# Will this change to a Trainium2 kernel pass its check?

The kernel runs 3 model parts in a row (w2v, aftf, olmo1) on the 8 cores of one Trainium2 chip. It is written with Tile and Bass and kept as a source tree under src/, which a build step joins into one file. The check builds it, runs it in the instruction-level simulator with the race detector on, and compares the outputs with a reference. The source before the change passes.

## The change

~~~diff
--- a/src/schedule.py
+++ b/src/schedule.py
@@ -91,7 +91,7 @@
         mlp.run(K, C, downs=range(4, 8))
         scatter(K, "p2_0_d1", "p2_0_s1")
         mlp.run(K, B, downs=(2, 3, 4))
-        finish.run(K, C, ("stg2", 2), olmo1_load.gate_up(K, "gate11") + olmo1_load.down(K, "dn00", "dn01"))
+        finish.run(K, C, ("stg2", 2), olmo1_load.gate_up(K, "gate11") + olmo1_load.down(K, "dn00"))
         olmo1_enter.run(K, a["y2"])
         mlp.run(K, B, downs=(5, 6))
         olmo1_enter.columns(K)
@@ -109,17 +109,18 @@
     names = ("p2_1_d0", "p2_1_d1", "p3_d0", "p3_d1", "y0_root", "y1_root1", "y2_root0", "y2_root1")
     with exchange.round_of(K, 8, *names):
         for q in range(4):
-            gateup.quarter(K, q, () if q else olmo1_load.down(K, "dn10", "dn11"))
+            gateup.quarter(K, q, () if q else olmo1_load.down(K, "dn01", "dn10", "dn11"))
         stores.store(K, *stores.stripe_moves(K, a["y0_root"], w2v.A.stripes), (K.outs[1][0:256, :], a["y1_root0"][:, :]))
         mlp.run(K, D, downs=range(8))
         scatter(K, "p2_1_d0", "p2_1_s0")
         scatter(K, "p2_1_d1", "p2_1_s1")
-        finish.run(K, B)
-        stores.send_stripes(K, a["y0_root"], w2v.B.stripes, a["yB"])
         for c in range(4):
             down.part(K, c)
             if c % 2:
                 scatter(K, f"p3_d{c // 2}", f"p3_s{c // 2}")
+            if c == 1:
+                finish.run(K, B)
+                stores.send_stripes(K, a["y0_root"], w2v.B.stripes, a["yB"])
         stores.store(K, *stores.stripe_moves(K, a["y0_root"], w2v.B.stripes))
         down.total(K, 0)
         stores.send_rows(K, a["y2_root0"], a["y3"][:, 0:1024])
~~~

## Review

The change moves the load of dn01 from one finish.run to gateup.quarter, and moves finish.run for B behind down.part 1. What does src/schedule.py show around these lines, before and after them?

~~~text
$ cat -n src/schedule.py | sed -n '60,139p'
60	        attend.steps(K, both, 5)
61	        pA()
62	        scatter(K, "mixB_d", "mixB_s")
63	        aftf_load.cast(K)
64	    with exchange.round_of(K, 5, "x1_d", "hB_d", "mix2_d", "h2_d0", "h2_d1"):
65	        finish.run(K, A, ("stg2", 0))
66	        enter.run(K, a["yA"])
67	        project.matmuls(K, B)
68	        project.columns(K, aftf_groups.ENTER)
69	        x1 = gather(K, "x1_d", "x1_s", later=True)
70	        project.norm(K, B)
71	        project.columns(K, B)
72	        x1()
73	        gather(K, "hB_d", "hB_s")
74	        near.flip(K)
75	        warm.run(K, 20)
76	        mix.run(K, aftf_load.late(K) + olmo1_load.gate_up(K, "up11"))
77	        scatter(K, "mix2_d", "mix2_s")
78	        mlp.run(K, B, (0, 1))
79	        project.matmuls(K, P, olmo1_load.gate_up(K, "up10", "gate10"))
80	        project.norm(K, P)
81	        mlp.run(K, B, (2,))
82	        for p in (C, D):
83	            project.columns(K, p)
84	            gather(K, p.hd, p.h)
85	        mlp.run(K, B, (3,), (0, 1))
86	        fold = olmo1_fold.Fold(K, 1)
87	        olmo1_fold.steps(K, fold, 8)
88	    with exchange.round_of(K, 7, "p2_0_d0", "p2_0_d1", "z3_d", "pB_d0", "pB_d1", "y0_root", "y1_root0"):
89	        mlp.run(K, C, range(4), range(4))
90	        scatter(K, "p2_0_d0", "p2_0_s0")
91	        mlp.run(K, C, downs=range(4, 8))
92	        scatter(K, "p2_0_d1", "p2_0_s1")
93	        mlp.run(K, B, downs=(2, 3, 4))
94	        finish.run(K, C, ("stg2", 2), olmo1_load.gate_up(K, "gate11") + olmo1_load.down(K, "dn00", "dn01"))
95	        olmo1_enter.run(K, a["y2"])
96	        mlp.run(K, B, downs=(5, 6))
97	        olmo1_enter.columns(K)
98	        z3 = gather(K, "z3_d", "z3_s", later=True)
99	        stores.send_stripes(K, a["y0_root"], w2v.A.stripes, a["yA"])
100	        stores.send_rows(K, a["y1_root0"], a["y2"][0:32, :])
101	        mlp.run(K, B, downs=(7,))
102	        mlp.run(K, D, range(4))
103	        down.residual(K)
104	        olmo1_fold.steps(K, fold)
105	        warm.run(K, 20)
106	        z3()
107	        scatter(K, "pB_d0", "pB_s0")
108	        scatter(K, "pB_d1", "pB_s1")
109	    names = ("p2_1_d0", "p2_1_d1", "p3_d0", "p3_d1", "y0_root", "y1_root1", "y2_root0", "y2_root1")
110	    with exchange.round_of(K, 8, *names):
111	        for q in range(4):
112	            gateup.quarter(K, q, () if q else olmo1_load.down(K, "dn10", "dn11"))
113	        stores.store(K, *stores.stripe_moves(K, a["y0_root"], w2v.A.stripes), (K.outs[1][0:256, :], a["y1_root0"][:, :]))
114	        mlp.run(K, D, downs=range(8))
115	        scatter(K, "p2_1_d0", "p2_1_s0")
116	        scatter(K, "p2_1_d1", "p2_1_s1")
117	        finish.run(K, B)
118	        stores.send_stripes(K, a["y0_root"], w2v.B.stripes, a["yB"])
119	        for c in range(4):
120	            down.part(K, c)
121	            if c % 2:
122	                scatter(K, f"p3_d{c // 2}", f"p3_s{c // 2}")
123	        stores.store(K, *stores.stripe_moves(K, a["y0_root"], w2v.B.stripes))
124	        down.total(K, 0)
125	        stores.send_rows(K, a["y2_root0"], a["y3"][:, 0:1024])
126	        finish.run(K, D)
127	        stores.send_rows(K, a["y1_root1"], a["y2"][32:64, :])
128	        stores.store(K, (K.outs[2][:, 0:1024], a["y2_root0"][:, :]))
129	        down.total(K, 1)
130	        stores.send_rows(K, a["y2_root1"], a["y3"][:, 1024:2048])
131	    stores.store(K, (K.outs[1][256:512, :], a["y1_root1"][:, :]))
132	    stores.store(K, (K.outs[2][:, 1024:2048], a["y2_root1"][:, :]))
133	def gather(K, dst, src, later=False):
134	    return exchange.gather(K, K.A[dst][:, :, :], K.A[src][:, :, :], later)
135	def scatter(K, dst, src, later=False):
136	    return exchange.scatter(K, K.A[dst][:, :, :], K.A[src][:, :, :], later)
~~~

Lines 94, 112 and 117 to 123 show both places: the old order puts finish.run for B and send_stripes ahead of down.part, and dn01 is loaded in the round opened at line 88. Where in src/ are olmo1_load.down, gateup.quarter, finish.run, down.part and send_stripes defined?

~~~text
$ grep -rnE '^def |^class ' src
src/olmo1/down.py:2:def part(K, ch):
src/olmo1/down.py:18:def residual(K):
src/olmo1/down.py:28:def total(K, h):
src/olmo1/gateup.py:3:def quarter(K, q, loads=()):
src/olmo1/fold.py:3:class Fold:
src/olmo1/fold.py:27:def steps(K, fold, n=None):
src/olmo1/enter.py:4:def run(K, y):
src/olmo1/enter.py:13:def columns(K):
src/olmo1/load.py:1:def vectors(K):
src/olmo1/load.py:4:def cast(K):
src/olmo1/load.py:6:def gate_up(K, *names):
src/olmo1/load.py:13:def down(K, *names):
src/main.py:3:def input_shard_spec():
src/main.py:5:def tile_stack_w2v_aftf_olmo1_kernel(tc, ins, outs):
src/schedule.py:18:def run(tc, ins, outs):
src/schedule.py:24:def stages(K):
src/schedule.py:133:def gather(K, dst, src, later=False):
src/schedule.py:135:def scatter(K, dst, src, later=False):
src/common/warm.py:2:def run(K, n):
src/common/section.py:3:def whole(t):
src/common/section.py:5:class Clock:
src/common/section.py:17:class Section:
src/common/section.py:35:def section(K, name):
src/common/arena.py:4:def width(shape, dtype):
src/common/arena.py:9:def check(plan):
src/common/arena.py:15:class Arena:
src/common/stream.py:3:class Stream:
src/common/stream.py:21:def folded(K, name, src, k=8):
src/common/stream.py:24:def blocked(K, name, src):
src/common/mlp.py:3:def chunks(T):
src/common/mlp.py:6:class Banks:
src/common/mlp.py:16:def up(K, s, p, banks, tiles):
src/common/mlp.py:31:def down(K, s, p, banks, tiles):
src/common/mlp.py:47:def run(K, p, ups=(), downs=(), beside=None, loads=(), every=1):
src/common/project.py:4:def matmuls(K, p, loads=()):
src/common/project.py:16:def norm(K, p):
src/common/project.py:31:def columns(K, p):
src/common/consts.py:10:def make(K):
src/common/finish.py:3:def run(K, p, stats=None, loads=()):
src/common/exchange.py:7:def round_of(K, transfers, *filled):
(108 lines in all)
~~~

The listing placed these functions: olmo1/load.py line 13, olmo1/gateup.py line 3, common/finish.py line 3, olmo1/down.py line 2; send_stripes was not among those printed. At which point does gateup.quarter issue its loads, and which tiles does it use?

~~~text
$ cat -n src/olmo1/gateup.py | sed -n '1,60p'
1	from src.common.section import section
2	from src.common.types import ACTF, ALU
3	def quarter(K, q, loads=()):
4	    nc, a = K.nc, K.A
5	    z, hid = a["z3_d"], a[f"hid3_s{q}"]
6	    half = q // 2
7	    with section(K, f"gateup{q}") as s:
8	        for j in range(2):
9	            ps, sg = a.pair[j], a[f"sg{j}"]
10	            for i, w in enumerate(("gate", "up")):
11	                for c in range(8):
12	                    piece = a[f"{w}{half}0"]
13	                    lhsT = piece[:, c, :].rearrange("p (m j) -> p m j", j=4)[:, :, 2 * (q % 2) + j]
14	                    s.last(s.pe, piece)
15	                    step = nc.tensor.matmul(ps[:, i, 0:256], lhsT=lhsT, rhs=z[:, :, 32 * c : 32 * c + 32], start=c == 0, stop=c == 7)
16	                full = s.pe.tick(step)
17	                if s.pe.n == 1:
18	                    K.stream.put(K, s, loads, full)
19	                if i == 0:
20	                    s.act.wait(full)
21	                    ready = s.act.tick(nc.scalar.activation(out=sg[:, :], in_=ps[:, 0, 0:256], func=ACTF.Silu))
22	            s.dve.wait(full, ready)
23	            done = s.dve.tick(nc.vector.tensor_tensor(out=hid[:, j, :], in0=sg[:, :], in1=ps[:, 1, 0:256], op=ALU.mult))
24	            s.free(done, a.pair[j], sg)
25	        s.last(s.pe, z)
26	        s.last(s.dve, hid)
~~~

gateup.py lines 17 and 18 pass the loads to K.stream.put after the first full group. What does put in common/stream.py wait for, and on which queue does it issue?

~~~text
$ cat -n src/common/stream.py | sed -n '1,40p'
1	from src.common.section import section, whole
2	RING = 8
3	class Stream:
4	    def __init__(self, tc):
5	        self.ring = [tc.alloc_semaphore(f"load{i}") for i in range(RING)]
6	        self.turn = 0
7	    def put(self, K, s, loads, *marks):
8	        s.sp.wait(*marks)
9	        for tensor, dst, src, *slow in loads:
10	            sem = self.ring[self.turn % RING]
11	            n = s.loads.get(sem.num, 0)
12	            if self.turn >= RING:
13	                K.nc.sync.wait_ge(sem, n)
14	            s.loads[sem.num] = n + 16
15	            K.nc.sync.dma_start(out=dst, in_=src, allow_slow_non_contiguous=bool(slow)).then_inc(sem, 16)
16	            s.done.setdefault((sem, n + 16), []).append(whole(tensor))
17	            self.turn += 1
18	    def issue(self, K, name, loads):
19	        with section(K, "load_" + name) as s:
20	            self.put(K, s, loads)
21	def folded(K, name, src, k=8):
22	    t = K.A[name]
23	    return t, whole(t), K.ins[src][:, :].rearrange("(p k) n -> p k n", k=k)
24	def blocked(K, name, src):
25	    t = K.A[name]
26	    return t, whole(t), K.ins[src][:, :].rearrange("(k p) n -> p k n", p=128)
~~~

put waits on its marks on sp, then takes ring semaphore turn % 8 and, once turn has reached 8, waits for that semaphore's count n before the DMA; n comes from s.loads. How does common/section.py keep loads and done?

~~~text
$ cat -n src/common/section.py | sed -n '1,70p'
1	from contextlib import contextmanager
2	ENGINES = ("tensor", "scalar", "vector", "gpsimd")
3	def whole(t):
4	    return t[tuple(slice(None) for _ in t.shape)]
5	class Clock:
6	    def __init__(self, section, engine, sem):
7	        self.section, self.engine, self.sem, self.n, self.seen = section, engine, sem, 0, {}
8	    def tick(self, step):
9	        step.then_inc(self.sem, 1)
10	        self.n += 1
11	        return self, self.n
12	    def wait(self, *marks):
13	        for clock, n in marks:
14	            if clock.section is self.section and self.seen.get(clock, 0) < n:
15	                self.seen[clock] = n
16	                self.engine.wait_ge(clock.sem, n)
17	class Section:
18	    def __init__(self, nc, sems, done):
19	        self.done, self.at_end, self.loads = done, {}, {}
20	        self.sp = Clock(self, nc.sync, None)
21	        self.clocks = [Clock(self, getattr(nc, e), sem) for e, sem in zip(ENGINES, sems)]
22	        self.pe, self.act, self.dve, self.pool = self.clocks
23	    def free(self, mark, *tensors):
24	        self.done.setdefault((mark[0].sem, mark[1]), []).extend(map(whole, tensors))
25	    def last(self, clock, *tensors):
26	        for t in tensors:
27	            self.at_end[clock, t.name] = t
28	    def close(self):
29	        for (clock, _), t in self.at_end.items():
30	            self.free((clock, clock.n), t)
31	        for c in self.clocks:
32	            if c.n:
33	                self.done.setdefault((c.sem, c.n), [])
34	@contextmanager
35	def section(K, name):
36	    done = {}
37	    with K.nc.named_scope(name), K.tc.tile_critical(name=name, done=done):
38	        s = Section(K.nc, K.sems, done)
39	        yield s
40	        s.close()
~~~

section.py line 19 starts loads empty in each section, and lines 24 to 33 hand completion marks to tile_critical through done. Where in src/ do the names dn00, dn01, dn10, dn11, gate11, yB and the p3 tiles appear?

~~~text
$ grep -rnE '"?dn[01{]|"yB"|p3_[ds]|gate11|y0_root|down_w|"stg' src
src/olmo1/down.py:4:    out = a[f"p3_s{ch // 2}"]
src/olmo1/down.py:11:                    dn, hid = a[f"dn{j // 4}{j // 2 % 2}"], a[f"hid3_s{j // 2}"]
src/olmo1/down.py:30:    parts, res, yT, y, ident = a[f"p3_d{h}"], a["y1T"], a[f"y3T{h}"], a["y3"], a["ident"]
src/olmo1/plan.py:3:AT = {"gate00": 0, "gate01": 8, "up00": 46, "up01": 54, "gate10": 16, "gate11": 54, "up10": 8, "up11": 54}
src/olmo1/plan.py:4:SPAN = {"gate00": (2, 15), "up00": (2, 15), "gate01": (2, 8), "up01": (2, 8), "gate10": (11, 16), "up10": (9, 16), "gate11": (13, 15), "up11": (9, 12)}
src/olmo1/plan.py:5:DOWN = {"dn00": (70, 13), "dn01": (78, 13), "dn10": (165, 16), "dn11": (26, 16)}
src/olmo1/plan.py:17:    **{f"p3_s{h}": ((102, 114)[h] * KB, (128, 8, 256), BF16, 17, 17) for h in range(2)},
src/olmo1/plan.py:18:    **{f"p3_d{h}": ((127 + 4 * h) * KB, (128, 8, 256), BF16, 16, 17) for h in range(2)},
src/olmo1/enter.py:6:    sc, z, x = a["stg2"][0:32, 2, :], a["zg2"], y[0:32, :]
src/olmo1/enter.py:11:        s.last(s.dve, y, z, a["stg2"])
src/schedule.py:65:        finish.run(K, A, ("stg2", 0))
src/schedule.py:88:    with exchange.round_of(K, 7, "p2_0_d0", "p2_0_d1", "z3_d", "pB_d0", "pB_d1", "y0_root", "y1_root0"):
src/schedule.py:94:        finish.run(K, C, ("stg2", 2), olmo1_load.gate_up(K, "gate11") + olmo1_load.down(K, "dn00", "dn01"))
src/schedule.py:99:        stores.send_stripes(K, a["y0_root"], w2v.A.stripes, a["yA"])
src/schedule.py:109:    names = ("p2_1_d0", "p2_1_d1", "p3_d0", "p3_d1", "y0_root", "y1_root1", "y2_root0", "y2_root1")
src/schedule.py:112:            gateup.quarter(K, q, () if q else olmo1_load.down(K, "dn10", "dn11"))
src/schedule.py:113:        stores.store(K, *stores.stripe_moves(K, a["y0_root"], w2v.A.stripes), (K.outs[1][0:256, :], a["y1_root0"][:, :]))
src/schedule.py:118:        stores.send_stripes(K, a["y0_root"], w2v.B.stripes, a["yB"])
src/schedule.py:122:                scatter(K, f"p3_d{c // 2}", f"p3_s{c // 2}")
src/schedule.py:123:        stores.store(K, *stores.stripe_moves(K, a["y0_root"], w2v.B.stripes))
src/common/arena.py:20:        for name, shape in (("y0_root", [1280, 1024]), ("y1_root0", [256, 1024]), ("y1_root1", [256, 1024]), ("y2_root0", [256, 1024]), ("y2_root1", [256, 1024])):
src/aftf/groups.py:4:PROJECT = SimpleNamespace(T=MINE, mix="mix2_d", w="wo2", x="xC", z="zg2", scratch="stg2", row=1, eps=EPS, after="bd2")
src/aftf/plan.py:34:    "stg2": (197 * KB + 512, (128, 3, 16), F32, 4, 15),
src/aftf/enter.py:7:    sc = a["stg2"][0:64, 0, :]
src/aftf/enter.py:13:        s.last(s.dve, x, a["zg2"], a["stg2"])
src/w2v/groups.py:7:        T=g.mine, mix=f"mix{n}_d", w="wo1", x="x" + n, z="zg", h=f"h{n}_s", scratch="stg1", row="AB".index(n), vec="vec1", gain=GM, bias=BM, eps=EPS,
src/w2v/groups.py:8:        after="bd1", banks=banks, hd=f"h{n}_d", wup="wup1", hid="hid" + n, bup=BUP, wdn="wdn1", ps=f"p{n}_s", pd=f"p{n}_d", y="y" + n, at=0,
src/w2v/plan.py:24:    "wdn1": (94 * KB, (128, 4, 1024), BF16, 0, 11),
src/w2v/plan.py:44:    "yB": (195 * KB, (96, 1024), BF16, 13, 14),
src/w2v/plan.py:50:    "stg1": (197 * KB + 768, (128, 2, 16), F32, 4, 13),
src/w2v/load.py:22:    return [blocked(K, "wo1", "w2v_w_o"), folded(K, "wup1", "w2v_w_up"), blocked(K, "wdn1", "w2v_w_down")]
~~~

olmo1/plan.py line 5 places dn01 at 78 from phase 13, w2v/plan.py line 44 gives yB phases 13 to 14, and p3_s sits at 102 and 114; the change edits no plan file. p3_s0 is written at 102 KB in phase 17. Which w2v tiles that finish.run for B could read lie at 102 to 106, 114 to 118 KB, or at the yB bytes?

~~~text
$ cat -n src/w2v/plan.py | sed -n '1,60p'
1	from src.common.types import BF16, F32
2	KB = 1024
3	PLAN = {
4	    **{f"xt{t}": ((46 + 2 * t) * KB, (128, 1024), BF16, 0, 0) for t in range(5)},
5	    "xe1": (56 * KB, (80, 1024), BF16, 0, 0),
6	    "h0_s": (58 * KB, (128, 8, 80), BF16, 0, 1),
7	    "h0_0": (0, (128, 8, 640), BF16, 0, 1),
8	    "h0_1": (10 * KB, (128, 8, 640), BF16, 0, 1),
9	    "wq1": (121 * KB, (128, 8, 128), BF16, 0, 1),
10	    "wk1": (123 * KB, (128, 8, 128), BF16, 0, 1),
11	    "wv1": (125 * KB, (128, 8, 128), BF16, 0, 1),
12	    "vT": (190 * KB, (128, 640), BF16, 1, 1),
13	    "qA": (135 * KB, (128, 512), BF16, 1, 6),
14	    "qB": (136 * KB, (128, 768), BF16, 1, 6),
15	    "kT": (137 * KB + 512, (128, 1280), BF16, 1, 6),
16	    "v": (140 * KB, (128, 10, 128), BF16, 1, 6),
17	    "p0": (142 * KB + 512, (128, 640), BF16, 2, 6),
18	    "p1": (142 * KB + 1792, (128, 640), BF16, 2, 6),
19	    "p2": (142 * KB + 3072, (128, 640), BF16, 2, 6),
20	    "p3": (142 * KB + 4352, (128, 640), BF16, 2, 6),
21	    **{f"pT{i}": ((181 * KB, 147 * KB + 512)[i // 2] + 4480 * (i % 2), (128, 5, 448), BF16, 2, 6) for i in range(4)},
22	    "wo1": (70 * KB, (128, 8, 1024), BF16, 0, 7),
23	    "wup1": (86 * KB, (128, 8, 512), BF16, 0, 9),
24	    "wdn1": (94 * KB, (128, 4, 1024), BF16, 0, 11),
25	    "xA": (102 * KB, (64, 1024), F32, 0, 8),
26	    "xB": (106 * KB, (96, 1024), F32, 0, 13),
27	    "xAb": (110 * KB, (64, 1024), BF16, 0, 1),
28	    "xBb": (112 * KB, (96, 1024), BF16, 0, 1),
29	    "mixA_s": (114 * KB, (128, 8, 64), BF16, 2, 4),
30	    "mixA_d": (115 * KB, (128, 8, 64), BF16, 0, 4),
31	    "mixB_s": (116 * KB, (128, 8, 96), BF16, 3, 7),
32	    "mixB_d": (117 * KB + 512, (128, 8, 96), BF16, 0, 7),
33	    "hA_s": (121 * KB, (128, 8, 64), BF16, 4, 6),
34	    "hB_s": (122 * KB, (128, 8, 96), BF16, 7, 9),
35	    "hA_d": (127 * KB, (128, 8, 512), BF16, 0, 6),
36	    "hB_d": (143 * KB, (128, 8, 768), BF16, 7, 9),
37	    "hidA": (159 * KB, (128, 4, 512), BF16, 6, 6),
38	    "hidB": (159 * KB, (128, 4, 768), BF16, 9, 11),
39	    **{f"pA_s{h}": (165 * KB + 4096 * h, (128, 8, 256), BF16, 6, 8) for h in range(2)},
40	    **{f"pA_d{h}": (173 * KB + 4096 * h, (128, 8, 256), BF16, 0, 8) for h in range(2)},
41	    **{f"pB_s{h}": (181 * KB + 6144 * h, (128, 8, 384), BF16, 11, 13) for h in range(2)},
42	    **{f"pB_d{h}": (143 * KB + 6144 * h, (128, 8, 384), BF16, 11, 13) for h in range(2)},
43	    "yA": (193 * KB, (64, 1024), BF16, 8, 10),
44	    "yB": (195 * KB, (96, 1024), BF16, 13, 14),
45	    "vec1_b": (199 * KB, (128, 40), BF16, 0, 1),
46	    "vec1": (197 * KB, (128, 40), F32, 0, 13),
47	    "bo1": (66 * KB, (96, 1024), BF16, 0, 1),
48	    "bd1": (68 * KB, (96, 1024), BF16, 0, 13),
49	    "st1": (62 * KB + 512, (128, 6, 16), F32, 0, 1),
50	    "stg1": (197 * KB + 768, (128, 2, 16), F32, 4, 13),
51	    "att1": (63 * KB, (128, 20, 4), F32, 2, 6),
52	    "zg": (64 * KB, (96, 1024), BF16, 4, 7),
53	}
~~~

w2v/plan.py puts xB at 106 KB, pB_d0 at 143 KB. Which tiles, PSUM pairs and engines does finish.run use, and in which order are its loads put?

~~~text
$ cat -n src/common/finish.py | sed -n '1,50p'
1	from src.common.section import section
2	from src.common.types import ALU
3	def run(K, p, stats=None, loads=()):
4	    nc, a, T = K.nc, K.A, p.T
5	    x, y, rows = a[p.x], a[p.y], slice(p.at, p.at + T)
6	    with section(K, f"finish_{p.y}{p.at}") as s:
7	        for half in range(2):
8	            ps, cols = a.bank(2 * half), slice(512 * half, 512 * half + 512)
9	            pd = a[f"{p.pd}{half}"]
10	            for j in range(4):
11	                for r in range(8):
12	                    mm = nc.tensor.matmul(ps[rows, 128 * j : 128 * j + 128], lhsT=pd[:, r, T * j : T * j + T], rhs=a["ident"][:, :], start=r == 0, stop=r == 7)
13	            full = s.pe.tick(mm)
14	            K.stream.put(K, s, () if half else loads, full)
15	            s.dve.wait(full)
16	            done = s.dve.tick(nc.vector.tensor_tensor(out=y[rows, cols], in0=x[rows, cols], in1=ps[rows, :], op=ALU.add))
17	            if stats:
18	                s.dve.wait(done)
19	                s.dve.tick(nc.vector.bn_stats(out=a[stats[0]][rows, stats[1], 2 + 6 * half : 8 + 6 * half], in_=y[rows, cols]))
20	                s.last(s.dve, a[stats[0]])
21	            s.last(s.pe, pd, a["ident"])
22	        s.last(s.dve, x, y, a.pair[0], a.pair[1])
~~~

Which tiles, PSUM pairs and engines do part, residual and total in src/olmo1/down.py use?

~~~text
$ cat -n src/olmo1/down.py | sed -n '1,60p'
1	from src.common.section import section
2	def part(K, ch):
3	    nc, a = K.nc, K.A
4	    out = a[f"p3_s{ch // 2}"]
5	    with section(K, f"down_olmo1_{ch}") as s:
6	        for half, (clock, copy) in enumerate(((s.dve, nc.vector.tensor_copy), (s.act, nc.scalar.copy))):
7	            ps = a.bank(2 * half + ch % 2)
8	            for n in range(2):
9	                cols = slice(512 * ch + 128 * (2 * half + n), 512 * ch + 128 * (2 * half + n) + 128)
10	                for j in range(8):
11	                    dn, hid = a[f"dn{j // 4}{j // 2 % 2}"], a[f"hid3_s{j // 2}"]
12	                    step = nc.tensor.matmul(ps[:, 256 * n : 256 * n + 256], lhsT=dn[:, j % 2, cols], rhs=hid[:, j % 2, :], start=j == 0, stop=j == 7)
13	                    s.last(s.pe, dn, hid)
14	            clock.wait(s.pe.tick(step))
15	            c = 128 * (ch % 2) + 64 * half
16	            dst = out[:, :, c : c + 64].rearrange("p s (n t) -> p n s t", n=2)
17	            s.free(clock.tick(copy(dst, ps.rearrange("p (n s t) -> p n s t", n=2, s=8))), out, a.pair[half])
18	def residual(K):
19	    nc, a = K.nc, K.A
20	    ps = a.half(6)[:, 0:256]
21	    with section(K, "residual_olmo1") as s:
22	        for n in range(8):
23	            step = nc.tensor.transpose(ps[:, 32 * n : 32 * n + 32], a["y2"][0:32, 128 * n : 128 * n + 128], a["ident"][0:32, 0:32])
24	        s.act.wait(s.pe.tick(step))
25	        s.act.tick(nc.scalar.copy(a["y1T"][:, :], ps))
26	        s.last(s.pe, a["y2"], a["ident"])
27	        s.last(s.act, a["y1T"], a.pair[3])
28	def total(K, h):
29	    nc, a = K.nc, K.A
30	    parts, res, yT, y, ident = a[f"p3_d{h}"], a["y1T"], a[f"y3T{h}"], a["y3"], a["ident"]
31	    with section(K, f"total_olmo1_{h}") as s:
32	        ps, rows = a.bank(4)[:, 0:256], a.half(6)[0:32, :]
33	        nc.tensor.matmul(ps, lhsT=ident[:, :], rhs=res[:, :], start=True, stop=False)
34	        for r in range(8):
35	            step = nc.tensor.matmul(ps, lhsT=ident[:, :], rhs=parts[:, r, :], start=False, stop=r == 7)
36	        s.dve.wait(s.pe.tick(step))
37	        s.pe.wait(s.dve.tick(nc.vector.tensor_copy(yT[:, :], ps)))
38	        for n in range(8):
39	            step = nc.tensor.transpose(rows[:, 128 * n : 128 * n + 128], yT[:, 32 * n : 32 * n + 32], ident[:, :])
40	        s.dve.wait(s.pe.tick(step))
41	        s.dve.tick(nc.vector.tensor_copy(y[:, 1024 * h : 1024 * h + 1024], rows))
42	        s.last(s.pe, parts, res, ident, yT)
43	        s.last(s.dve, y, a.pair[2], a.pair[3])
~~~

finish.py lines 6 to 22 use pair[0] and pair[1], banks 0 and 2; down.py line 7 uses banks 0 to 3 in the same pairs. Open hazards: semaphore counts after the transfer order changes, pair reuse, dn01 bytes. How does exchange.py count transfers?

~~~text
$ cat -n src/common/exchange.py | sed -n '1,80p'
1	from contextlib import contextmanager
2	from concourse import mybir
3	from concourse.replica_groups import get_cc_xor_peer_info
4	from src.common.section import whole
5	from src.common.types import CORES, GROUPS
6	@contextmanager
7	def round_of(K, transfers, *filled):
8	    outs = [whole(K.A[n]) for n in filled]
9	    with K.tc.collective(replica_groups=GROUPS, shared_outs=outs, sems=transfers) as cc:
10	        K.round = (cc, iter(cc.sems))
11	        yield
12	        assert next(K.round[1], None) is None, "the round has transfers left"
13	def send(K, dst, src, later, **how):
14	    cc, sems = K.round
15	    arrived = next(sems)
16	    with K.nc.named_scope("send_" + src.tensor.name):
17	        inc = cc.remote_dma_broadcast_einops(dst, src, remote_sem=arrived, **how)
18	        if later:
19	            return lambda: cc.wait_inc(arrived, inc, acquire=[dst], block_collective=True)
20	        cc.wait_inc(arrived, inc, acquire=[dst])
21	def gather(K, dst, src, later=False):
22	    flat = src if len(src.shape) == 2 else src.rearrange("p k t -> p (k t)")
23	    return send(K, dst, flat, later, repeat="R p c -> S p R c")
24	def scatter(K, dst, src, later=False):
25	    return send(K, dst, src, later, rearrange="R p S c -> S p R c")
26	def to_root(K, dst, parts):
27	    cc, sems = K.round
28	    arrived = next(sems)
29	    for place, src in parts(0):
30	        K.nc.scalar.dma_start(out=place, in_=src)
31	    for arm in K.tc.SwitchCoreId([mybir.EngineType.Pool], n=128):
32	        rank = arm.logical % CORES
33	        if rank:
34	            peer = get_cc_xor_peer_info(arm.logical, rank)
35	            for place, src in parts(rank):
36	                cc.remote_dma(place, src, remote_sem=arrived, pid=peer.peer_pid, routing_id=peer.peer_routing_id, dma_engine_mask=peer.peer_dma_mask)
37	        else:
38	            masks = [get_cc_xor_peer_info(arm.logical + r, r).peer_dma_mask for r in range(1, CORES)]
39	            cc.wait_entry_barrier(synchronizes=[whole(dst)])
40	            cc.wait_inc(arrived, len(parts(0)) * sum(m.bit_count() for m in masks), acquire=[whole(dst)])
~~~

exchange.py lines 9 to 40 give each transfer its own semaphore from cc.sems, and 8 sends still follow in the round of 8 transfers, so the count hazard moves to order alone. Nothing read yet shows how sections sharing the semaphores are ordered. Where do the pages under docs/ describe done=?

~~~text
$ grep -rnE 'done=|tile_critical\(' docs
(library or docs, not printed)
~~~

The grep pointed to docs/trainium-docs/programming-models/02-tile.md lines 135 to 160 for done=, which says values count from section entry. What do these lines require of every tile, semaphore value and later access?

~~~text
$ cat -n docs/trainium-docs/programming-models/02-tile.md | sed -n '116,172p'
(library or docs, not printed)
~~~

02-tile.md lines 147 to 160 say that, under done=, Tile holds a body instruction for prior work on the tensors it touches, and raises the body's own wait_ge values on a listed semaphore by what that semaphore had counted on entry; this answers sharing. dn01 is used in down.py line 11 and loaded at no place in schedule.py between lines 94 and 112. What does the check report for the changed kernel?

## Verdict

1. The change loads dn01 in gateup.quarter 0 instead of finish.run for C, and puts finish.run for B with its send_stripes after down.part 1 and the p3_d0 scatter.
2. dn01 bytes: 78 to 86 KB. stream.py line 16 lists the load in done; 02-tile.md says that, under done=, a tile listed there holds back later code that hinges on what the body did with it until its value is reached. down.py line 11 picks the tile and line 12 reads it later.
3. Ring: the order gate11, dn00, dn01, dn10, dn11 is kept, so stream.py line 10 gives each the same semaphore; counts start at section entry.
4. SBUF: p3_s0 ends at 106 KB, where xB begins; pB_d lies at 143 to 155, yB at 195 to 197. p3_d0 at 127 to 131 touches none of them.
5. PSUM: down.py line 7 and finish.py line 8 share pair[0] and pair[1]; both sections list the pairs under the reading engine's mark, so Tile adds the waits.
6. Transfers: eight sends remain, each with its own slot (exchange.py lines 15 and 28), in one order on all cores. The store of B still follows its send.
7. The heaviest risk, the send order and shared pairs, closes on these lines: the kernel likely passes.

Forecast: passes.

## The check

~~~text
tile_stack_w2v_aftf_olmo1.py: 37 modules, 1234 lines
Relative error of output 0 in the simulator: 3.564e-03
Relative error of output 1 in the simulator: 4.761e-03
Relative error of output 2 in the simulator: 5.818e-03
1 passed
~~~

## What the pass rests on

The check passed with the largest relative error 5.818e-03 on output 2. A pass does not show which wait holds finish.run for B apart from down.part 2 in pair[0] and pair[1]. How do the docs describe the race detector: by recorded order between accesses, or by their times?

~~~text
$ grep -rnE '[Rr]ace.?[Dd]etect|RaceCondition|happens.before' docs
(library or docs, not printed)
~~~

The grep pointed to docs/trainium-docs/memories/02-psum.md lines 189 to 206: accesses of two engines to the same bank and quadrant of PSUM are reported when nothing orders them, even on different bytes, so the docs line speaks of order. What do these lines say about which pairs are reported and how?

~~~text
$ cat -n docs/trainium-docs/memories/02-psum.md | sed -n '180,212p'
(library or docs, not printed)
~~~

02-psum.md line 206 says the race detector reports two engines' unordered accesses to one PSUM bank quadrant, as PsumBankConflict. finish.py line 22 lists pair[0] and pair[1] under DVE's count. For xB alone, does listing them under PE's count leave down.part 2 unordered with that section's DVE reads?

In finish.py, line 22 frees pair[0] and pair[1] at the DVE count, after DVE's adds have read banks 0 and 2. In the changed order the next PE section on these banks is down.part 2, which writes bank 0 and then bank 2. With the pairs listed at the PE count for B, PE's matmuls of down.part 2 need not wait for DVE's adds of finish.run for B. The race detector should then report an unordered PE write against a DVE read in PSUM.

~~~diff
--- a/src/common/finish.py
+++ b/src/common/finish.py
@@ -19,5 +19,6 @@
                 s.dve.tick(nc.vector.bn_stats(out=a[stats[0]][rows, stats[1], 2 + 6 * half : 8 + 6 * half], in_=y[rows, cols]))
                 s.last(s.dve, a[stats[0]])
             s.last(s.pe, pd, a["ident"])
-        s.last(s.dve, x, y, a.pair[0], a.pair[1])
+        s.last(s.dve, x, y)
+        s.last(s.pe if p.x == "xB" else s.dve, a.pair[0], a.pair[1])
 
~~~

Data race: the race detector should report PE matmuls of down.part 2 against the DVE tensor_tensor of finish.run for B on pair[0] or pair[1], as PsumBankConflict or RaceCondition.

~~~text
tile_stack_w2v_aftf_olmo1.py: 37 modules, 1235 lines
E   concourse.bass_interp.WorkerRaceCondition: Worker process crashed during simulation: 6 (exit code 1)
E   Worker 6 raised bass_rust.PsumBankConflict: PSUM bank conflict (core 5): PE WRITE(pair0) and the earlier DVE READ(pair0) both use PSUM bank 0, partitions 0-31, and nothing orders them: the earlier instruction is DVE instruction #276 and engine PE is only synchronized with DVE instructions through #275. Two engines may not access one 2048-byte PSUM bank within the same 32-partition quadrant at the same time, reads included and whether or not their bytes overlap (here partitions 0-95 on DVE and 0-127 on PE): the bank is one single-ported RAM per partition and the hardware does not arbitrate. On trn2 the NEFF runs to completion and NRT reports TRAINIUM_NC_ERROR_TYPE_PSUM_COLLISION (NRT_EXEC_COMPLETED_WITH_ERR, code 1004), a colliding read can return corrupted data and a colliding Activation or DVE write is mostly dropped; measured for every pairing of a PE write, an Activation read or write and a DVE read or write in one block, clean across quadrants and across banks. Order the two with a semaphore wait, or put them on different banks. (neuron-cc's scheduler fences such pairs, in a 
E   Prior Instruction I-3294 : DVE TensorTensor wait:S[steps_vector]>=240 out=[dt.bfloat16@timed_kernel/yB_150_set:[[1024, 96], [1, 512]]] in=[dt.float32@timed_kernel/xB_128_set:[[1024, 96], [1, 512]], dt.float32@pair0_set:[[1024, 96], [1, 512]]] op=AluOpType.add  update:S[steps_vector]++1 layer=timed_kernel/finish_yB0
E   Current Instruction I-3707 :  PE Matmult wait:S[steps_tensor]>=180 out=[dt.float32@pair0_set:[[1024, 128], [1, 256]]] in=[dt.bfloat16@timed_kernel/hid3_s0_221_set:[[512, 128], [1, 256]], dt.bfloat16@timed_kernel/dn00_209_set+1024:[[4096, 128], [1, 128]]] start_tensor_calc=True stop_tensor_calc=False tile_size=(128, 128) tile_position=(0, 0)  layer=timed_kernel/down_olmo1_2
E   Prior READ AP: PhysicalAccessPattern(ap=[[1024, 96], [1, 512]], offset=0, dtype=dt.float32, dynamic_ap_info=None, memref='pair0', memsetref='pair0_set', shape_register=None, bass_ap=None)
E   Current WRITE AP: PhysicalAccessPattern(ap=[[1024, 128], [1, 256]], offset=0, dtype=dt.float32, dynamic_ap_info=None, memref='pair0', memsetref='pair0_set', shape_register=None, bass_ap=None)
E   Prior Instruction Traceback:
E     File "test_sim_stack_w2v_aftf_olmo1.py", line 1161, in test_tile_stack_w2v_aftf_olmo1
E       _rtest()
E     File "test_sim_stack_w2v_aftf_olmo1.py", line 867, in test_tile_stack_w2v_aftf_olmo1
E       _ret = tile_stack_w2v_aftf_olmo1_kernel(tc, ins, outs)
E     File "src/main.py:6, in tile_stack_w2v_aftf_olmo1_kernel
E       schedule__run(tc, ins, outs)
E     File "src/schedule.py:23, in schedule__run
E       schedule__stages(K)
E     File "src/schedule.py:122, in schedule__stages
E       common_finish__run(K, B)
E     File "src/common/finish.py:16, in common_finish__run
E       done = s.dve.tick(nc.vector.tensor_tensor(out=y[rows, cols], in0=x[rows, cols], in1=ps[rows, :], op=common_types__ALU.add))
E   Current Instruction Traceback:
E     File "test_sim_stack_w2v_aftf_olmo1.py", line 1161, in test_tile_stack_w2v_aftf_olmo1
E       _rtest()
E     File "test_sim_stack_w2v_aftf_olmo1.py", line 867, in test_tile_stack_w2v_aftf_olmo1
E       _ret = tile_stack_w2v_aftf_olmo1_kernel(tc, ins, outs)
E     File "src/main.py:6, in tile_stack_w2v_aftf_olmo1_kernel
E       schedule__run(tc, ins, outs)
E     File "src/schedule.py:23, in schedule__run
E       schedule__stages(K)
E     File "src/schedule.py:118, in schedule__stages
E       olmo1_down__part(K, c)
E     File "src/olmo1/down.py:12, in olmo1_down__part
E       step = nc.tensor.matmul(ps[:, 256 * n : 256 * n + 256], lhsT=dn[:, j % 2, cols], rhs=hid[:, j % 2, :], start=j == 0, stop=j == 7)
1 failed
~~~

## Why

In the changed order, down.part 2 follows finish.run for B, and both use pair[0] and pair[1]. finish.py line 22 lists these pairs at the DVE count, after the adds of line 16 have read them. With the pairs listed at the PE count for xB alone, the run failed with PsumBankConflict: the PE matmul of down_olmo1_2 wrote pair0, bank 0, unordered with the DVE add of finish_yB0. The DVE listing thus orders these two on bank 0. The report names pair0 alone, so pair[1] is not shown. The runs do not isolate the later dn01 load or the new transfer order; both are in the passing run.

In these runs, finish.run for B followed by a down.part held with the pairs listed at the count of DVE, their reader, and failed with them at that of PE, their writer.

Read before the verdict: src/schedule.py:60-139, src/olmo1/gateup.py:1-60, src/common/stream.py:1-40, src/common/section.py:1-70, src/w2v/plan.py:1-60, src/common/finish.py:1-50, src/olmo1/down.py:1-60, src/common/exchange.py:1-80, docs/trainium-docs/programming-models/02-tile.md:116-172.
